# Will this change to a Trainium2 kernel pass its check?

The kernel runs 4 model parts in a row (falcon, t5enc, olmo, t5dec) on the 8 cores of one Trainium2 chip. It is written with Tile and Bass and kept as a source tree under src/, which a build step joins into one file. The check builds it, runs it in the instruction-level simulator with the race detector on, and compares the outputs with a reference. The source before the change passes.

## The change

~~~diff
--- a/src/falcon/down.py
+++ b/src/falcon/down.py
@@ -54,14 +54,14 @@
     deps = [*k.hid_ready[s], *k.ready_down[i]]
     pe = k.op(f"{tag}.{i}.{lo}", {"pe": (mm_us(width, KF), k.scoped(tag, section))}, deps, 50 + s, opens=bank)
     copied = k.op(f"{tag}.{i}.{lo}.copy", {"act": (act_us(width), lambda: None)}, [pe], 9, closes=[pe])
-    k.sent = arrived = _to_distance(k, s, i, cut, part, copied)
+    k.summed, k.sent = pe, _to_distance(k, s, i, cut, part, copied)
     add = lambda: k.nc.vector.tensor_tensor(rest[:, cut], rest[:, cut], k.recv[s][:, i - 1, cut], ALU.add)
-    return k.op(f"{tag}.{i}.{lo}.add", {"dve": (dve_us(width), k.scoped(tag, add))}, [arrived, *so_far], 50 + s)
+    return k.op(f"{tag}.{i}.{lo}.add", {"dve": (dve_us(width), k.scoped(tag, add))}, [k.sent, *so_far], 50 + s)
 def _to_distance(k, s, i, cut, part, copied):
     name, engines = f"part{s}_{i}_{cut.start}", ALL_ENGINES if i == 1 else NEAR_ENGINES
     dst = k.recv[s][:, i - 1, cut]
-    return k.exchange(name, to_distance(name, engines, i, part[:], dst), "down", [dst], [copied], 8, 6.0 if s < NS - 1 else 3.0)
-def plan_rows_to_all(k, s, ready):
+    return k.exchange(name, to_distance(name, engines, i, part[:], dst), "down", [dst], [copied], 8, 3.0)
+def plan_rows_to_all(k, s, ready, summed, sent):
     nc, tag = k.nc, f"rows{s}"
     turned = Later(lambda: k.tagged("st", (P, DC // P, P), BF16, name="rows_t"))
     def turn():
@@ -80,12 +80,12 @@
         for n in range(2):
             columns_to_all(k.ex, f"sums{s}", landing[n:P:32], k.sum_rows[s][n:P:32, :], group="rows")
         k.ex.arrive(f"sums{s}", [k.landing_sums[s]])
-    t = k.op(f"{tag}.turn", {"pe": (mm_us(P, 4), k.scoped(tag, turn))}, [ready], 49, opens="st")
+    t = k.op(f"{tag}.turn", {"pe": (mm_us(P, 4), k.scoped(tag, turn))}, [ready, summed], 49, opens="st")
     q = k.op(f"{tag}.squares", {"act": (act_us(DC), k.scoped(tag, squares))}, [ready], 8)
     o = k.op(f"{tag}.out", {"dve": (0.7, k.scoped(tag, out))}, [t, q], 5, closes=[t])
-    k.send(tag, send, [o], 5, 12.0)
-def plan_natural_rows(k, s, deps):
-    _to_rank0(k, s, slice(0, DC), deps, {0: k.final[s][:].unsqueeze(1), **{r: t[:] for r, t in k.natural[s].items()}})
+    a = k.send(tag, send, [o, sent], 5, 12.0)
+    places = {0: k.final[s][:].unsqueeze(1), **{r: t[:] for r, t in k.natural[s].items()}}
+    _to_rank0(k, s, slice(0, DC), [ready, a], places)
 def _to_rank0(k, s, cut, deps, places):
     name, width = f"natural{s}.{cut.start}", cut.stop - cut.start
     runs = sorted(places)
--- a/src/falcon/stages.py
+++ b/src/falcon/stages.py
@@ -3,7 +3,7 @@
 from src.common.planner import Planned
 from src.falcon.attention import plan_attention, plan_exchange_mix
 from src.falcon.config import DC, NB, NS
-from src.falcon.down import plan_down, plan_last_rows, plan_natural_rows, plan_rows_to_all
+from src.falcon.down import plan_down, plan_last_rows, plan_rows_to_all
 from src.falcon.mlp import plan_load_w_down, plan_load_w_up, plan_up
 from src.falcon.oproj import plan_ln2, plan_loads_o, plan_o_proj
 from src.falcon.plan import BANKS, plan
@@ -67,12 +67,11 @@
     for s in range(NS):
         for lo, width, done[s] in plan_down(k, s):
             if s < NS - 1:
-                plan_rows_to_all(k, s, done[s])
                 behind_slot(s, done[s])
             else:
                 plan_last_rows(k, s, lo, width, done[s])
         if s:
-            plan_natural_rows(k, s - 1, [done[s - 1], k.sent])
+            plan_rows_to_all(k, s - 1, done[s - 1], k.summed, k.sent)
     k.planner.run()
     k.ex.settle_all()
     tiles = (k.xT[i // 2][:, block(i % 2, 4), :] for i in range(6))
~~~

## Review

The change moves the row broadcast of each slot to after the down product of the next slot and alters one exchange lead. Who writes and reads the tiles that the moved operations touch, in lines 1 to 70 of src/falcon/down.py?

~~~text
$ cat -n src/falcon/down.py | sed -n '1,70p'
1	from src.common.config import ALU, BF16, F32, KB, P, block
2	from src.common.handover import columns_to_all, store_rows, to_rank0
3	from src.common.norms import in_two, square_sums
4	from src.common.pe import accumulate, transposes
5	from src.common.planner import Later, act_us, dve_us, mm_us
6	from src.common.routes import ALL_ENGINES, NEAR_ENGINES, lanes_to_rank0, to_distance
7	from src.falcon.config import DC, KF, NS
8	def _down_order(s):
9	    if s < NS - 1:
10	        return [(i, 0, DC) for i in (1, 2, 3, 0)]
11	    others = lambda lo, n: [(i, lo, n) for i in (1, 2, 3)]
12	    own = [(0, lo, P) for lo in range(0, DC, P)]
13	    return [*others(0, 256), own[0], *others(256, 128), *others(384, 128), *own[1:]]
14	def plan_down(k, s):
15	    rest = k.tile(f"rest{s}", [P, DC], F32, key="rest", plus=s * 2 * KB)
16	    sum_base = lambda: k.nc.vector.tensor_tensor(rest[:], k.x2[s][:], k.b_down[:], ALU.add)
17	    base = k.op(f"down{s}.base", {"dve": (0.6, k.scoped(f"down{s}", sum_base))}, [k.hid_ready[s][0]], 50 + s)
18	    got, done = {c: base for c in range(0, DC, P)}, []
19	    for n, (i, lo, width) in enumerate(_down_order(s)):
20	        bank, cut, columns = ("acc", "s0", "acc", "s1")[n % 4], slice(lo, lo + width), range(lo, lo + width, P)
21	        if s == NS - 1 and not i:
22	            bank = "pv" if lo < 2 * P else "acc"
23	        so_far = {got[c] for c in columns}
24	        if i:
25	            got.update(dict.fromkeys(columns, _plan_other(k, s, i, cut, bank, rest, so_far)))
26	        else:
27	            done.append((lo, width, _plan_own(k, s, cut, bank, rest, so_far)))
28	    return done
29	def _matmuls(k, s, i, cut, acc, f0, count):
30	    pairs = ((k.hid[s][:, f, :], k.w_down[i][f // 4][:, f % 4, cut]) for f in range(f0, f0 + count))
31	    return accumulate(k.nc, acc.opened()[:, : cut.stop - cut.start], pairs, start=f0 == 0, stop=f0 + count == KF)
32	def _plan_own(k, s, cut, bank, rest, so_far):
33	    name, width = f"down{s}.0.{cut.start}", cut.stop - cut.start
34	    acc = Later(lambda: k.tagged(bank, (P, DC), name="down"))
35	    steps = []
36	    for f0 in range(0, KF, 4):
37	        needs = [k.hid_ready[s][f0 // 4], k.ready_down[0][f0 // 4]]
38	        steps.append((f0, mm_us(width, 4), lambda f0=f0: _matmuls(k, s, 0, cut, acc, f0, 4), needs))
39	    first, prev = k.chain(name, f"down{s}", bank, steps, 50 + s)
40	    final = lambda: k.nc.vector.tensor_tensor(k.final[s][:, cut], acc[:, :width], rest[:, cut], ALU.add)
41	    cost = 0.1 + dve_us(width)
42	    return k.op(f"{name}.final", {"dve": (cost, k.scoped(f"down{s}", final))}, [prev, *so_far], 5, closes=[first])
43	def _plan_other(k, s, i, cut, bank, rest, so_far):
44	    tag, lo, width = f"down{s}", cut.start, cut.stop - cut.start
45	    acc = Later(lambda: k.tagged(bank, (P, DC), name="down"))
46	    part = k.tile(f"part{s}_{i}_{lo}", [P, width], key="part", plus=((3 * s + i - 1) * DC + lo) * 2)
47	    def section():
48	        acc.open()
49	        done = {("act", 1): [part, acc[:]], ("pe", 1): [k.hid[s], *k.w_down[i]]}
50	        with k.relay.section(f"{tag}_{i}", done) as relay:
51	            relay.step("pe", _matmuls(k, s, i, cut, acc, 0, KF))
52	            relay.wait(k.nc.scalar, "pe", 1)
53	            relay.step("act", k.nc.scalar.copy(part[:], acc[:, :width]))
54	    deps = [*k.hid_ready[s], *k.ready_down[i]]
55	    pe = k.op(f"{tag}.{i}.{lo}", {"pe": (mm_us(width, KF), k.scoped(tag, section))}, deps, 50 + s, opens=bank)
56	    copied = k.op(f"{tag}.{i}.{lo}.copy", {"act": (act_us(width), lambda: None)}, [pe], 9, closes=[pe])
57	    k.sent = arrived = _to_distance(k, s, i, cut, part, copied)
58	    add = lambda: k.nc.vector.tensor_tensor(rest[:, cut], rest[:, cut], k.recv[s][:, i - 1, cut], ALU.add)
59	    return k.op(f"{tag}.{i}.{lo}.add", {"dve": (dve_us(width), k.scoped(tag, add))}, [arrived, *so_far], 50 + s)
60	def _to_distance(k, s, i, cut, part, copied):
61	    name, engines = f"part{s}_{i}_{cut.start}", ALL_ENGINES if i == 1 else NEAR_ENGINES
62	    dst = k.recv[s][:, i - 1, cut]
63	    return k.exchange(name, to_distance(name, engines, i, part[:], dst), "down", [dst], [copied], 8, 6.0 if s < NS - 1 else 3.0)
64	def plan_rows_to_all(k, s, ready):
65	    nc, tag = k.nc, f"rows{s}"
66	    turned = Later(lambda: k.tagged("st", (P, DC // P, P), BF16, name="rows_t"))
67	    def turn():
68	        t = turned.open()
69	        transposes(nc, ((t[:, b, :], k.final[s][:, block(b)]) for b in range(DC // P)), k.const.ident[:])
70	    def squares():
~~~

Those lines show k.sent set by each remote part in line 57 and the exchange lead 6.0 or 3.0 in line 63. The rest of src/falcon/down.py was not shown. What do the row operations read and write, and which waits do they carry?

~~~text
$ cat -n src/falcon/down.py | sed -n '64,140p'
64	def plan_rows_to_all(k, s, ready):
65	    nc, tag = k.nc, f"rows{s}"
66	    turned = Later(lambda: k.tagged("st", (P, DC // P, P), BF16, name="rows_t"))
67	    def turn():
68	        t = turned.open()
69	        transposes(nc, ((t[:, b, :], k.final[s][:, block(b)]) for b in range(DC // P)), k.const.ident[:])
70	    def squares():
71	        square_sums(nc, k.turned[s][:], k.final[s][:], k.sums[s][:])
72	    def out():
73	        nc.vector.tensor_copy(k.turned[s][:].rearrange("p (b t) -> p b t", t=P), turned[:])
74	        in_two(nc.vector, k.sum_cols[s][:, 0:2], k.sums[s][:])
75	        nc.vector.transpose(k.sum_rows[s][:], k.sum_cols[s][:])
76	    def send():
77	        columns_to_all(k.ex, tag, k.xT[s][:], k.turned[s][:], group="rows")
78	        k.ex.arrive(tag)
79	        landing = k.landing_sums[s].rearrange("p (r c) -> p r c", r=8)
80	        for n in range(2):
81	            columns_to_all(k.ex, f"sums{s}", landing[n:P:32], k.sum_rows[s][n:P:32, :], group="rows")
82	        k.ex.arrive(f"sums{s}", [k.landing_sums[s]])
83	    t = k.op(f"{tag}.turn", {"pe": (mm_us(P, 4), k.scoped(tag, turn))}, [ready], 49, opens="st")
84	    q = k.op(f"{tag}.squares", {"act": (act_us(DC), k.scoped(tag, squares))}, [ready], 8)
85	    o = k.op(f"{tag}.out", {"dve": (0.7, k.scoped(tag, out))}, [t, q], 5, closes=[t])
86	    k.send(tag, send, [o], 5, 12.0)
87	def plan_natural_rows(k, s, deps):
88	    _to_rank0(k, s, slice(0, DC), deps, {0: k.final[s][:].unsqueeze(1), **{r: t[:] for r, t in k.natural[s].items()}})
89	def _to_rank0(k, s, cut, deps, places):
90	    name, width = f"natural{s}.{cut.start}", cut.stop - cut.start
91	    runs = sorted(places)
92	    def place(rank):
93	        first = max(r for r in runs if r <= rank)
94	        return places[first][:, rank - first, cut]
95	    def send():
96	        sets, piece = {name: range(1, 8)}, (k.final[s][:, cut], place)
97	        to_rank0(k.ex, sets, [piece], own=False, lanes=lanes_to_rank0(small=width <= P), group="rows")
98	    pairs = []
99	    for first in runs:
100	        end = first + places[first].shape[1]
101	        for lo, hi in ((first, min(end, 4)), (max(first, 4), end)):
102	            if lo < hi:
103	                rows = slice((2 * s + lo // 4) * P, (2 * s + lo // 4 + 1) * P)
104	                dst = k.prog.outs[0][rows, :].rearrange("p (c n) -> p c n", n=DC)
105	                pairs.append((dst[:, lo % 4 : lo % 4 + hi - lo, cut], places[first][:, lo - first : hi - first, cut]))
106	    arrived = k.send(f"gather{s}.{cut.start}", send, deps, 5, 4.0)
107	    emit = k.scoped(f"store{s}", lambda: store_rows(k.tc, pairs))
108	    k.op(f"store{s}.{cut.start}", {"sp": (0.5, emit)}, [arrived], 60)
109	def plan_last_rows(k, s, lo, width, ready):
110	    _to_rank0(k, s, slice(lo, lo + width), [ready], {0: k.rows[:]})
~~~

The same lines leave open where the row operations stand among the others. Which operations in src/falcon/stages.py come before and after the moved ones?

~~~text
$ cat -n src/falcon/stages.py | sed -n '1,80p'
1	from src.common.config import F32, KB, KD, P, block
2	from src.common.handover import NextX
3	from src.common.planner import Planned
4	from src.falcon.attention import plan_attention, plan_exchange_mix
5	from src.falcon.config import DC, NB, NS
6	from src.falcon.down import plan_down, plan_last_rows, plan_natural_rows, plan_rows_to_all
7	from src.falcon.mlp import plan_load_w_down, plan_load_w_up, plan_up
8	from src.falcon.oproj import plan_ln2, plan_loads_o, plan_o_proj
9	from src.falcon.plan import BANKS, plan
10	from src.falcon.qkv import plan_ln1_qkv
11	from src.falcon.start import plan_constants, plan_zero_scores
12	class Falcon(Planned):
13	    def __init__(self, prog):
14	        super().__init__(prog, "falcon", plan(), BANKS)
15	def up_to_hidden(k):
16	    k.w_up, k.ready_up, k.w_down, k.ready_down = {}, {}, {}, {}
17	    k.hid, k.hid_ready, k.up_read = {}, {}, {}
18	    k.h_mid = k.tile("h_mid", [P, 8, KD // 4 * P], key="h", plus=8 * KB)
19	    k.h_in = k.tile("h_in", [P, 8, KD // 2 * P])
20	    k.mix_in = [k.tile(f"mix_in{s}", [P, 8, 2, P], key="mix_in", plus=s * 4 * KB) for s in range(NS)]
21	    k.h2 = [k.tile(f"h2_{s}", [P, 4, 4, P], key="h2", plus=s * 4 * KB) for s in range(NS)]
22	    k.st2 = [k.tile(f"st2_{s}", [P, 4, 6], F32) for s in range(NS)]
23	    k.ex.open(18, [k.h_mid, k.h_in, *k.mix_in, *k.h2, *k.st2])
24	    plan_constants(k)
25	    plan_zero_scores(k)
26	    plan_ln1_qkv(k)
27	    plan_loads_o(k)
28	    k.junk = [(k.tile(f"junk{n}", [P, 512], key="junk", plus=n * KB), None) for n in range(2)]
29	    mix_src = [k.tile(f"mix_src{s}", [P, 2, 2, P], key="mix_src", plus=s * KB) for s in range(NS)]
30	    mixed = [plan_attention(k, j, mix_src[j // 2]) for j in range(NB)]
31	    sent = [plan_exchange_mix(k, s, mix_src[s], mixed[2 * s : 2 * s + 2]) for s in range(NS)]
32	    stats = [plan_o_proj(k, s, sent[s]) for s in range(NS)]
33	    k.h2_in = [plan_ln2(k, s, stats[s]) for s in range(NS)]
34	    qkv = lambda b: [k.k_done[b], k.q_done[b], k.v_done[b], k.v_done[b + 1]]
35	    plan_load_w_up(k, 0, k.x_read, 1.3, pace=k.k_done[4])
36	    plan_load_w_up(k, 2, [*k.x2_ready, k.x_done[1]], 1.4, pace=k.k_done[4])
37	    plan_load_w_up(k, 3, qkv(0) + qkv(2), 1.5, pace=k.k_done[4])
38	    plan_load_w_up(k, 1, qkv(4) + qkv(6), 1.6)
39	    for s in range(NS):
40	        after = [k.last_exp]
41	        if s:
42	            after.append(k.settle(f"settle_h2_{s - 1}", "h2", k.h2_in[s - 1], 8.0, 8.5))
43	        plan_up(k, s, [k.h2_in[s], k.o_done[2]], after)
44	    plan_load_w_down(k, 1, qkv(6), 1.7, pace=k.hid_ready[1][1])
45	    plan_load_w_down(k, 2, mixed, 1.8)
46	    plan_load_w_down(k, 3, k.up_read[3][0:1], 1.9)
47	    plan_load_w_down(k, 0, k.up_read[3][1:2], 2.0)
48	    k.planner.run()
49	    k.ex.settle_all()
50	def down_and_rows(k, guest, landing_sums):
51	    k.rows = k.tile("rows3", [P, 8, DC], key="rows", plus=3 * 8 * KB)
52	    k.final = [k.tile(f"final{s}", [P, DC], key="mix_src", plus=s * KB) for s in range(NS - 1)]
53	    k.final.append(k.rows[:, 0, :])
54	    k.turned = [k.tile(f"turned{s}", [P, DC]) for s in range(NS - 1)]
55	    k.sums = [k.tile(f"sums{s}", [P, 1], F32) for s in range(NS - 1)]
56	    k.sum_cols, k.sum_rows = ([k.tile(f"sum_{name}{s}", [P, 32]) for s in range(NS - 1)] for name in ("cols", "rows"))
57	    for cols in k.sum_cols:
58	        k.nc.gpsimd.memset(cols[:], 0.0)
59	    k.landing_sums = landing_sums()
60	    k.xT = [k.tile(f"xT{s}", [P, 8, DC], key="rows", plus=s * 8 * KB) for s in range(NS - 1)]
61	    counts = ((("nat0", 1, 7),), (("nat1", 1, 7),), (("nat2", 1, 5), ("nat2_6", 6, 1), ("nat2_7", 7, 1)))
62	    k.natural = [{first: k.tile(name, [P, n, DC]) for name, first, n in slot} for slot in counts]
63	    k.recv = [k.tile(f"recv{s}", [P, 3, DC], key="recv", plus=s * 3 * KB) for s in range(NS)]
64	    k.ex.open(33, [*k.recv, k.rows, *k.xT, *k.landing_sums, *(t for slot in k.natural for t in slot.values())])
65	    behind_slot = guest(k, k.up_read[NS - 1][3])
66	    done = {}
67	    for s in range(NS):
68	        for lo, width, done[s] in plan_down(k, s):
69	            if s < NS - 1:
70	                plan_rows_to_all(k, s, done[s])
71	                behind_slot(s, done[s])
72	            else:
73	                plan_last_rows(k, s, lo, width, done[s])
74	        if s:
75	            plan_natural_rows(k, s - 1, [done[s - 1], k.sent])
76	    k.planner.run()
77	    k.ex.settle_all()
78	    tiles = (k.xT[i // 2][:, block(i % 2, 4), :] for i in range(6))
79	    k.prog.next_x = NextX([t.rearrange("p c (b t) -> p (c b) t", t=P) for t in tiles], sums=k.landing_sums)
~~~

The lines of src/falcon/down.py name send, exchange and the planner without their definitions. The stages lines showed behind_slot as the return of guest, planned before the moved rows now. Hazards to settle: cyclic waits between banks and exchanges, exchange semaphore counts, lost waits on xT and natural tiles, bank st. How does the planner in src/common/planner.py order operations and banks?

~~~text
$ cat -n src/common/planner.py | sed -n '1,80p'
1	from src.common.config import F32
2	from src.common.order import behind
3	from src.common.program import Layer
4	def mm_us(n, count=1):
5	    return count * max(n / 1950.0 + 0.0005, 0.026)
6	def act_us(n, scaled=False):
7	    return (0.27 if scaled else 0.18) + n / 1200.0
8	def dve_us(n, rate=1):
9	    return 0.07 + n / (960.0 * rate)
10	def load_us(mbytes):
11	    return mbytes / 0.29
12	SEM_US = 0.12
13	class Op:
14	    __slots__ = ("name", "ways", "deps", "prio", "opens", "closes", "lag", "end", "seq", "engine", "last", "pace")
15	    def __init__(self, name, ways, deps, prio, opens, closes, lag, seq, pace):
16	        self.name, self.ways, self.prio, self.lag = name, ways, prio, lag
17	        self.opens = (opens,) if isinstance(opens, str) else opens or ()
18	        self.closes = [c if isinstance(c, tuple) else (c, c.opens[0]) for c in closes]
19	        self.deps = [d for d in (*deps, pace) if d is not None]
20	        self.seq, self.end, self.engine, self.last, self.pace = seq, None, None, None, pace
21	class Planner:
22	    def __init__(self, banks, pace):
23	        self.ops, self.clock, self.draw = [], {}, pace
24	        self.slots = {tag: [0.0] * n for tag, n in banks.items()}
25	        self.turn = {tag: 0 for tag in banks}
26	    def op(self, name, ways, deps=(), prio=0, opens=None, closes=(), lag=SEM_US, pace=None):
27	        one = Op(name, ways, deps, prio, opens, list(closes), lag, len(self.ops), pace)
28	        self.ops.append(one)
29	        return one
30	    def _start(self, o, eng):
31	        ready = 0.0
32	        for d in o.deps:
33	            ready = max(ready, d.end + (d.lag if d.engine != eng else 0.0))
34	        for tag in o.opens:
35	            slot = self.slots[tag][self.turn[tag]]
36	            if slot is None:
37	                return None
38	            ready = max(ready, slot)
39	        return max(ready, self.clock.get(eng, 0.0))
40	    def _pick(self, avail):
41	        first, able = {}, {}
42	        for o in avail:
43	            found = [(s + cost, s, eng) for eng, (cost, _) in o.ways.items() if (s := self._start(o, eng)) is not None]
44	            if found:
45	                _, start, eng = min(found)
46	                able.setdefault(eng, []).append((start, o))
47	                first[eng] = min(first.get(eng, start), start)
48	        assert able, "planner: every available op waits for a PSUM bank, such as " + avail[0].name
49	        eng = min(first, key=first.get)
50	        start, o = min(
51	            ((start, o) for start, o in able[eng] if start <= first[eng] + 0.02), key=lambda so: (so[1].prio, so[1].seq)
52	        )
53	        return o, eng, start
54	    def run(self):
55	        waits, users, avail, held = {}, {}, [], {}
56	        for o in self.ops:
57	            pending = [d for d in o.deps if d.end is None]
58	            for d in pending:
59	                users.setdefault(d, []).append(o)
60	            if pending:
61	                waits[o] = len(pending)
62	            else:
63	                avail.append(o)
64	        self.ops = []
65	        while avail:
66	            o, eng, start = self._pick(avail)
67	            avail.remove(o)
68	            for tag in o.opens:
69	                turn = self.turn[tag]
70	                held[o, tag], self.slots[tag][turn] = turn, None
71	                self.turn[tag] = (turn + 1) % len(self.slots[tag])
72	            cost, emit = o.ways[eng]
73	            o.engine, o.end = eng, start + cost
74	            self.clock[eng] = o.end
75	            o.last = emit()
76	            if o.pace:
77	                self.draw(o.last, o.pace.last)
78	            for opener, tag in o.closes:
79	                assert (opener, tag) in held, f"planner: {o.name} closes {opener.name}, which holds no bank"
80	                self.slots[tag][held.pop((opener, tag))] = o.end + SEM_US
~~~

The planner emits an operation after its listed dependencies, picks by start time, priority and sequence, and withholds a bank until its closing operation is emitted. What do send and exchange return, and which engine carries an exchange?

~~~text
$ cat -n src/common/planner.py | sed -n '80,131p'
80	                self.slots[tag][held.pop((opener, tag))] = o.end + SEM_US
81	            for u in users.get(o, ()):
82	                waits[u] -= 1
83	                if not waits[u]:
84	                    del waits[u]
85	                    avail.append(u)
86	        assert not waits, "planner: unreachable ops, such as " + next(iter(waits)).name
87	class Later:
88	    def __init__(self, make):
89	        self.make, self.tile = make, None
90	    def open(self):
91	        self.tile = self.make()
92	        return self.tile
93	    def opened(self):
94	        return self.open() if self.tile is None else self.tile
95	    def __getitem__(self, key):
96	        return self.tile[key]
97	class Planned(Layer):
98	    def __init__(self, prog, name, plan, tags):
99	        super().__init__(prog, name, plan)
100	        pace = lambda later, earlier: behind(self.tc, later, earlier, "pacing")
101	        self.planner = Planner({tag: len(order) for tag, order in tags.items()}, pace)
102	        self.planner.clock["sp"] = 0.9
103	        self.op = self.planner.op
104	        self.turns = {tag: self.banks(order) for tag, order in tags.items()}
105	    def tagged(self, tag, shape, dtype=F32, name=None):
106	        return self.turns[tag].next(list(shape), dtype, name or tag)
107	    def scoped(self, scope, emit):
108	        def run():
109	            with self.nc.named_scope(scope):
110	                return emit()
111	        return run
112	    def chain(self, name, scope, tag, steps, prio, after=None):
113	        first = prev = None
114	        for step, us, emit, deps in steps:
115	            ways, opens = {"pe": (us, self.scoped(scope, emit))}, None if first else tag
116	            prev = self.op(f"{name}.{step}", ways, [prev or after, *deps], prio, opens=opens)
117	            first = first or prev
118	        return first, prev
119	    def load(self, name, mbytes, loads, deps=(), prio=0, pace=None, lag=2.3, parts=False):
120	        emit = lambda: (self.stream.load_parts if parts else self.stream.load)(loads)
121	        return self.op(name, {"sp": (load_us(mbytes), emit)}, deps, prio, lag=lag, pace=pace)
122	    def send(self, name, emit, deps, prio, lag):
123	        return self.op(name, {"pool": (0.5, self.scoped(name, emit))}, deps, prio, lag=lag)
124	    def exchange(self, name, plan, group, zones, deps, prio, lag):
125	        def emit():
126	            self.ex.send(plan, group)
127	            self.ex.arrive(name, zones)
128	        return self.send(name, emit, deps, prio, lag)
129	    def settle(self, name, group, sent, us, prio):
130	        a = self.op(name + ".wait", {name: (us, lambda: None)}, [sent], lag=0.0)
131	        return self.op(name, {"pool": (0.1, self.scoped(name, lambda: self.ex.settle(group)))}, [a], prio)
~~~

Lines 122 to 128 show that a send returns an operation emitted on pool, so the lag of 3.0 or 6.0 enters the modelled start times. What semaphores and groups does src/common/exchange.py set?

~~~text
$ cat -n src/common/exchange.py | sed -n '1,75p'
1	from contextlib import ExitStack
2	import concourse.bass as bass
3	from concourse import mybir
4	from src.common.config import CHIP, ENG, N_CORES
5	from src.common.routes import ARMS, address, mask_of, rank_of
6	BY_SENDER = dict(repeat="R p f -> S p R f")
7	ROWS = dict(repeat="R p f -> S (R p) f")
8	SPREAD = dict(repeat="R (i j) f -> S (R i) (j f)", sizes={"i": 16, "j": 8})
9	TOKENS = dict(rearrange="R (S t) c -> S (t R) c")
10	TOKENS_STACKED = dict(rearrange="R (S t) c -> S (R t) c")
11	OWN_SENDS = "own sends"
12	class Group:
13	    def __init__(self, slot):
14	        self.slot, self.due, self.sources = slot, dict.fromkeys(range(N_CORES), 0), {r: [] for r in range(N_CORES)}
15	class Exchange:
16	    def __init__(self, tc):
17	        self.tc, self.cc = tc, None
18	    def open(self, slots, landing, alternate=False):
19	        self.close()
20	        self.landing, self.block = [t[:] for t in landing], ExitStack()
21	        self.cc = self.block.enter_context(
22	            self.tc.collective(
23	                replica_groups=CHIP, sems=slots, shared_outs=self.landing, alternate_barrier_sems=alternate
24	            )
25	        )
26	        self.slots, self.owed, self.groups, self.sent, self.over, self.taken = {}, {}, {}, {}, [], 0
27	    def close(self):
28	        if self.cc is not None:
29	            self.settle_all()
30	            assert self.taken == len(self.cc.sems) and not self.owed, (self.taken, list(self.owed))
31	            self.block.close()
32	            self.cc = None
33	    def land(self, *tiles):
34	        self.landing.extend(t[:] for t in tiles)
35	    def slot(self, name):
36	        if name not in self.slots:
37	            if self.over and name[0] != "settled":
38	                self.slots[name] = self.over.pop(0)
39	            else:
40	                assert self.taken < len(self.cc.sems), f"{name}: the block has {self.taken} semaphores"
41	                self.slots[name], self.taken = self.cc.sems[self.taken], self.taken + 1
42	        return self.slots[name]
43	    def reuse(self, *names):
44	        self.over += [self.slots[name] for name in names]
45	    def _group(self, name):
46	        if name not in self.groups:
47	            self.groups[name] = Group(self.slot(("settled", name)))
48	        return self.groups[name]
49	    def _owe(self, name, rank, count, aps):
50	        counts, zones = self.owed.setdefault(name, (dict.fromkeys(range(N_CORES), 0), []))
51	        counts[rank] += count
52	        zones.extend(ap for ap in aps if not any(ap is one for one in zones))
53	    def broadcast(self, name, dst, src, pattern, group=None):
54	        one = group and self._group(group)
55	        count = self.cc.remote_dma_broadcast_einops(
56	            dst, src, remote_sem=self.slot(name), local_sem=one.slot if one else None, **pattern
57	        )
58	        trigger = self.cc.last_trigger.ins
59	        self.sent.setdefault(name, []).append(trigger)
60	        self.tc.add_to_no_dep_group(OWN_SENDS, trigger)
61	        for rank in range(N_CORES):
62	            self._owe(name, rank, count, [dst])
63	            if one:
64	                one.due[rank] += self.tc.nc.gpsimd.remote_dma_broadcast_local_sem_inc
65	                one.sources[rank].append(src)
66	    def send(self, plan, group=None, then=None, engines=(ENG.Pool,), forget=False):
67	        one, seen = group and self._group(group), set()
68	        steps = {rank: plan(rank) for rank in range(N_CORES)}
69	        for rank, sends in steps.items():
70	            for name, moves in sends:
71	                self.slot(name)
72	                for lanes, _, dsts in moves:
73	                    for to, dst in dsts:
74	                        self._owe(name, to, len(lanes), [dst])
75	        for arm in self.tc.SwitchCoreId(list(engines), n=ARMS):
~~~

Lines 18 to 48 give each name its own semaphore unless freed ones stand in over, and line 30 asserts the exact count. How do arrive, settle and settle_all wait?

~~~text
$ cat -n src/common/exchange.py | sed -n '75,139p'
75	        for arm in self.tc.SwitchCoreId(list(engines), n=ARMS):
76	            rank = rank_of(arm)
77	            for name, moves in steps[rank]:
78	                transfers, taken = [], 0
79	                for lanes, src, dsts in moves:
80	                    mask = mask_of(lanes)
81	                    assert not mask & taken, (name, rank, lanes)
82	                    taken |= mask
83	                    to = []
84	                    for core, dst in dsts:
85	                        rid, pnc = address(arm, core, mask)
86	                        to.append(bass.Dst(dst, rid=rid, pnc=pnc, write_sem=self.slot(name).sem))
87	                    transfers.append(bass.RemoteDMATransfer(dma_engine_mask=mask, srcs=[src], dsts=to))
88	                    if one and rank not in seen:
89	                        one.sources[rank].append(src)
90	                sent = self.cc.remote_dma_fused(transfers, local_sem=one.slot if one else None)
91	                if forget:
92	                    self.tc.declare_no_dep(sent.ins, group=OWN_SENDS, reason="no bytes in common with them")
93	                if one and rank not in seen:
94	                    one.due[rank] += taken.bit_count()
95	            seen.add(rank)
96	            if then:
97	                then(rank)
98	    def arrive(self, name, aps=None, hold=False):
99	        counts, zones = self.owed.pop(name)
100	        assert len(set(counts.values())) == 1, (name, counts)
101	        return self.cc.wait_inc(
102	            self.slot(name), counts[0], acquire=zones if aps is None else aps, block_collective=hold
103	        )
104	    def arrive_at(self, rank, name, aps):
105	        return self.cc.wait_inc(self.slot(name), self.owed[name][0][rank], acquire=aps)
106	    def forget_owed(self, names):
107	        for name in names:
108	            self.owed.pop(name, None)
109	    def exchange(self, name, dst, src, pattern, group=None):
110	        self.broadcast(name, dst, src, pattern, group)
111	        return self.arrive(name)
112	    def settle(self, name):
113	        group = self.groups[name]
114	        due, group.due = group.due, dict.fromkeys(range(N_CORES), 0)
115	        sources, group.sources = group.sources, {r: [] for r in range(N_CORES)}
116	        if len(set(due.values())) == 1:
117	            every = []
118	            for ap in (ap for r in range(N_CORES) for ap in sources[r]):
119	                if not any(ap is one for one in every):
120	                    every.append(ap)
121	            self._settled(group, due[0], every)
122	        elif any(due.values()):
123	            for arm in self.tc.SwitchCoreId([ENG.Pool], n=ARMS):
124	                self._settled(group, due[rank_of(arm)], sources[rank_of(arm)])
125	    def _settled(self, group, count, sources):
126	        if count:
127	            self.cc.wait_inc(group.slot, count, acquire_for_writing=sources, block_collective=True)
128	    def settle_all(self, but=()):
129	        for name in self.groups:
130	            if name not in but:
131	                self.settle(name)
132	    def forget(self, name, inst):
133	        for trigger in self.sent[name]:
134	            every = mybir.DependencyQuery.ANY_SYNC
135	            self.tc.declare_no_dep(inst.ins, trigger, query=every, reason="the arrivals cover this core's own block")
136	        return inst
137	    def forget_all(self, inst):
138	        self.tc.declare_no_dep(inst.ins, group=OWN_SENDS, reason="the arrivals cover this core's own block")
139	        return inst
~~~

Lines 98 to 131 show arrive waiting on the summed count of one name, and settle waiting on a group count for writing back over the sources. The rows sends use group rows. In src/falcon/plan.py, which tile regions and banks does the falcon layer own, in particular acc, s0, s1, st, pv, rows, natural, recv and part?

~~~text
$ cat -n src/falcon/plan.py | sed -n '1,19p'
1	from src.common.arena import X_AT, Plan
2	from src.common.config import KB
3	SBUF = dict(
4	    w_up0=0, w_up1=16,
5	    x_late=0,
6	    h_in=16,
7	    w_o=32, mix_in=48,
8	    h2=64,
9	    x2=80,
10	    mix_src=88,
11	    x=92, xn=100, h=108, w_qkv=124, v=148, ka=153, qa=161, pt=169, mix=181, junk=182,
12	    w_up2=92, w_up3=108,
13	    w_down1=124, w_down2=140, recv=156, part=168, rest=181,
14	    nat0=81, nat1=116, nat2=76, nat2_6=123, nat2_7=180,
15	)
16	BANKS = dict(acc=(0, 1), s0=(2,), s1=(3,), st=(4,), pv=(6, 7))
17	def plan():
18	    fixed = {name: at * KB for name, at in SBUF.items()}
19	    return Plan({**fixed, "rows": X_AT["t5enc"]}, [(189 * KB, 204 * KB), (91 * KB, 92 * KB)])
~~~

src/falcon/plan.py places nat0 at 81, x2 at 80 and nat2 at 76 KB. Which lines of src/falcon/oproj.py create x2 and b_down and read x2?

~~~text
$ grep -rnE 'k\.x2\b|x2_|"x2|b_down =|hid\{s\}|over =|over\b' src/falcon/oproj.py
12:    nc, k.x2, k.x2_ready, k.o_done = k.nc, [], [], {}
22:    b_down = k.filled("b_down", [P, DC], on_all(k.ins["b_down"][:]))
23:    bias, k.b_down = k.load("biases", 0.25, [b_o, b_down], [k.x_done[1]], prio=1.1), b_down.tile
29:        x2 = k.tile(f"x2_{s}", [P, DC], F32, key="x2", plus=s * 2 * KB)
33:        k.x2_ready.append(k.op(f"x2_{s}", {"dve": (0.6, add)}, [loaded, bias, k.k_done[2]], 9))
34:        k.x2.append(x2)
46:    add = lambda: nc.vector.tensor_tensor(k.x2[s][:], acc[:], k.x2[s][:], ALU.add)
47:    stats = lambda: nc.vector.bn_stats(k.st2[s][:, 0, :], k.x2[s][:])
48:    a = k.op(f"{tag}.add", {"dve": (0.7, k.scoped(tag, add))}, [prev, k.x2_ready[s]], 8, closes=[first])
62:        nc.vector.tensor_scalar(xn[:], k.x2[s][:], mv[:, 0:1], rs[:], ALU.subtract, ALU.mult)
~~~

Line 29 of src/falcon/oproj.py makes x2 in F32 at 2 KB steps, so nat0 (81 to 88 KB) lies over x2_3, which down3.base reads; its order against gathers is a hazard. Where does the library's collective define wait_inc and name block_collective?

~~~text
$ grep -rnE 'def (wait_inc|remote_dma_fused|remote_dma_broadcast_einops|collective|add_to_no_dep_group|declare_no_dep)|block_collective|shared_outs|last_trigger' lib/concourse
(library or docs, not printed)
~~~

The grep points to lines 607 to 771 of lib/concourse/tile.py, where block_collective bears on whether an arrival on a semaphore of the block executes. That would change what an arrival guards. The wait_inc definition begins at line 727. When do the waits of wait_inc execute?

~~~text
$ cat -n lib/concourse/tile.py | sed -n '686,765p'
(library or docs, not printed)
~~~

Those lines of lib/concourse/tile.py say that a wait_inc on one of the block's own semaphores, not a kept one, does not execute by itself unless block_collective is set; so the old k.sent and the new a, as predecessors of the gather, set its place in the emission order and execute no wait for the landings. The order of the engines is left: src/common/program.py holds the Layer class and makes the contexts. Under which schedule does it run the program?

~~~text
$ cat -n src/common/program.py | sed -n '1,59p'
1	from contextlib import contextmanager
2	from src.common.arena import Arena, Banks, size_of
3	from src.common.config import BF16, F32, P
4	from src.common.constants import Constants
5	from src.common.exchange import Exchange
6	from src.common.order import Relay
7	from src.common.pe import keep_warm
8	from src.common.stream import Load, Stream
9	class Program:
10	    def __init__(self, tc, ins, outs, sbuf, psum):
11	        self.tc, self.nc, self.ins, self.outs = tc, tc.nc, ins, outs
12	        self.arena = Arena(sbuf, psum)
13	        self.stream, self.exchange, self.relay = Stream(tc), Exchange(tc), Relay(tc)
14	        self.const = Constants(tc.nc, self.arena)
15	        self.next_x = None
16	        self._pids = {}
17	    def pid(self, engine):
18	        if engine.engine not in self._pids:
19	            self._pids[engine.engine] = engine.partition_id()
20	        return self._pids[engine.engine]
21	@contextmanager
22	def program(tc, ins, outs):
23	    with (
24	        tc.sbuf_pool(name="arena", bufs=1) as sbuf,
25	        tc.psum_pool(name="banks", bufs=1) as psum,
26	        tc.manual_schedule(),
27	    ):
28	        prog = Program(tc, ins, outs, sbuf, psum)
29	        yield prog
30	        prog.exchange.close()
31	class Layer:
32	    def __init__(self, prog, name, plan):
33	        self.prog, self.name, self.plan = prog, name, plan
34	        self.tc, self.nc, self.const = prog.tc, prog.nc, prog.const
35	        self.stream, self.ex, self.relay = prog.stream, prog.exchange, prog.relay
36	        self.ins = {k[len(name) + 1 :]: v for k, v in prog.ins.items() if k.startswith(name + "_")}
37	        self.t = {}
38	    def tile(self, name, shape, dtype=BF16, **how):
39	        self.t[name] = self.prog.arena.tile(self.plan, name, shape, dtype, **how)
40	        return self.t[name]
41	    def tiles(self, name, count, shape, dtype=BF16, **how):
42	        return [self.tile(f"{name}{n}", shape, dtype, **how) for n in range(count)]
43	    def filled(self, name, shape, src, out=None, **how):
44	        tile = self.tile(name, shape, **how)
45	        return Load(tile, src, out and out(tile))
46	    def filled_parts(self, name, count, shape, src, key=None):
47	        place = lambda n: {} if key is None else dict(key=key, plus=n * size_of(shape, BF16))
48	        return [self.filled(f"{name}{n}", shape, src(n), **place(n)) for n in range(count)]
49	    def bank(self, name, shape, dtype=F32, n=()):
50	        index = self.plan.banks[name]
51	        self.plan.asked.add(("bank", name))
52	        for one in (n,) if isinstance(n, int) else n:
53	            index = index[one]
54	        return self.prog.arena.bank(f"{name}_b{index}", index, shape, dtype)
55	    def banks(self, order):
56	        return Banks(self.prog.arena, order)
57	    def keep_warm(self, n, bank):
58	        ps = self.prog.arena.bank(f"warm_b{bank}", bank, [P, 512])
59	        keep_warm(self.nc, n, ps[:], self.const.zeros)
~~~

The program runs under a manual schedule. The detector's landing rule was not read, and the x2 against nat0 hazard stays open.

## Verdict

1. The change plans rows s after slot s+1, adds summed and sent as predecessors, lets the natural gather follow the rows send, and lowers a modelled lag from 6.0 to 3.0.
2. Order of engines: program.py line 26 uses a manual schedule; planner.py lines 54 to 86 emit each operation after its predecessors. One emission order for all cores makes a new cycle of waits unlikely.
3. Banks: turn opens st (plan.py line 16, bank 4) and out closes it. Neither turn nor out is needed by the product behind summed, so the planner can go on.
4. Counts: exchange.py lines 35 to 42 give rows, sums and parts separate slots; no slot is added, and the rows group is settled with executed waits in settle_all. No new count is reachable.
5. Memory: final, turned, recv and part have the same addresses; squares and turn keep their data waits on final, and out reads rows_t and sums.
6. Weightiest risk: nat0 (81 to 88 KB) lies over x2_3, read by down3.base. The arrivals here, on the block's own semaphores and without block_collective, do not execute by themselves, so neither k.sent nor a proves remote reads finished. The old order had the same gap in the lines read; the new gather follows final, rows and parts on Pool, likely later. The rule that closes it was not read, so it stays open, weighed as unlikely.
7. Result: likely passes.

Forecast: passes.

## The check

~~~text
tile_stack_falcon_t5_olmo_t5dec.py: 50 modules, 3290 lines
Relative error of output 0 in the simulator: 4.741e-03
Relative error of output 1 in the simulator: 6.374e-03
Relative error of output 2 in the simulator: 7.238e-03
Relative error of output 3 in the simulator: 8.209e-03
1 passed
~~~

## What the pass rests on

The changed kernel passed. The moved broadcast of slot 2 is now planned after the parts of slot 3, so the arrival's acquire of xT is the candidate; the planner deps set the emission order. In src/t5enc/qkv.py, which engine reads the rows and the sums?

~~~text
$ cat -n src/t5enc/qkv.py | sed -n '1,45p'
1	from src.common.config import ALU, AX, CW, D, KD, P, block
2	from src.common.norms import in_two, inv_root, inv_root_act, times_rows
3	from src.common.pe import accumulate, column_to_all, project_T
4	from src.t5enc.config import DH, HEADS, RMS_EPS
5	from src.t5enc.plan import weight
6	def row_stats(e, s):
7	    two, columns = slice(2 * s, 2 * s + 2), e.sumc[s % 2]
8	    e.nc.vector.transpose(*(t.rearrange("p (r c) -> p r c", c=32) for t in (columns[:], e.sums[s])))
9	    by_tile = columns[:].rearrange("p (g r c) -> p g r c", g=2, c=32)[:, :, :, 0:2]
10	    e.nc.vector.tensor_reduce(out=e.ssx[:, two], in_=by_tile, axis=AX.XY, op=ALU.add)
11	    split = e.split[:, 4 * s : 4 * s + 4].rearrange("p (i n) -> p i n", n=2)
12	    inv_root_act(e.nc, e.rstd[:, two], e.ssx[:, two], 1.0 / D, RMS_EPS)
13	    in_two(e.nc.vector, split, e.rstd[:, two])
14	def rows_of(e, col, out_rows):
15	    e.nc.vector.transpose(e.rowf[:], col[:])
16	    for q in range(4):
17	        e.nc.gpsimd.partition_broadcast(
18	            out_rows[:, 32 * q : 32 * q + 32], e.rowf[32 * q : 32 * q + 1, :], channels=P
19	        )
20	def rstd_of(e, ssq, rstd, split=None):
21	    inv_root(e.nc, rstd, ssq, 1.0 / D, RMS_EPS, e.const.minus_half[:, 0:1])
22	    if split is not None:
23	        in_two(e.nc.gpsimd, split, rstd)
24	def row_broadcast(e, split, out_row):
25	    bank = e.next_bank()
26	    column_to_all(e.nc, bank[:, 0:P], [split[:, n : n + 1] for n in range(2)], e.const.ident[:])
27	    e.nc.vector.tensor_copy(out_row, bank[:, 0:P])
28	def project_qk(e, which, i):
29	    bank, x = e.next_bank(), lambda k: e.xT[i][:, k, :]
30	    project_T(e.nc, lambda m: bank[:, block(m)], lambda k, m: weight(e, which, k, block(m)), x)
31	    return lambda: scale_qk(e, which, i, bank)
32	def scale_qk(e, which, i, bank):
33	    nc = e.nc
34	    out = (e.qt if which == "w_q" else e.kt)[:, :, block(i)]
35	    ps = bank[:, 0 : 2 * P].rearrange("p (m t) -> p m t", m=2)
36	    if which == "w_q":
37	        rb = e.rb[:, block(i)].unsqueeze(1).broadcast_to([P, 2, P])
38	        nc.vector.scalar_tensor_tensor(out, ps[:, :, ::-1], 0.125, rb[:, :, ::-1], ALU.mult, ALU.mult)
39	    else:
40	        times_rows(nc, out, ps, e.rb[:, block(i)])
41	def project_v(e, b):
42	    bank = e.next_bank()
43	    accumulate(e.nc, bank[:, 0:CW], ((e.xT[b][:, k, :], weight(e, "w_v", k, slice(0, CW))) for k in range(KD)))
44	    values = bank[:, 0:CW].rearrange("p (h d) -> p h d", h=HEADS)
45	    return lambda: e.nc.vector.tensor_scalar(e.v[:, b, :, 0:DH], values, e.rstd[:, b : b + 1], None, ALU.mult)
~~~

The readers in the encoder must be linked to the tiles of the falcon layer. Which lines of src/t5enc assign or read xT, ssq and next_x?

~~~text
$ grep -rnE 'xT\b|\.ssq\b|next_x|wait_inc|acquire' src/t5enc
src/t5enc/stages.py:28:    e.ssq = [e.tile(f"ssq_in{n}", [P, 8 * 32 * len(SSQ_GROUPS[n])]) for n in range(3)]
src/t5enc/stages.py:29:    for ssq in e.ssq:
src/t5enc/stages.py:31:    return [ssq[:, 0 : 8 * 32] for ssq in e.ssq]
src/t5enc/stages.py:40:    nc.gpsimd.memset(e.ssq[3][:], 0.0)
src/t5enc/stages.py:49:        own_blocks(e.nc.gpsimd, e.xres[:, :, block(i)], e.xT[i], e.prog.pid(e.nc.gpsimd))
src/t5enc/stages.py:52:    e.ex.open(24, [*e.mix, *e.ssq, e.own])
src/t5enc/stages.py:66:    e.prog.next_x = NextX([e.rows[i][:].rearrange("p r c -> p (r c)") for i in range(N_NEXT)], e.own)
src/t5enc/stages.py:67:    e.prog.next_x.behind = e.hid_all[NT - 1][:]
src/t5enc/plan.py:92:    e.ssq.append(t("ssq_in3", [8 * 32 * len(SSQ_GROUPS[3])]))
src/t5enc/plan.py:96:    e.xT, e.sums = e.prog.next_x.rows, e.prog.next_x.sums
src/t5enc/ffn.py:38:        done["mul", 3] = [e.ssq[ssq_group(i + 1)], e.sst[(i + 1) % 2]]
src/t5enc/qkv.py:29:    bank, x = e.next_bank(), lambda k: e.xT[i][:, k, :]
src/t5enc/qkv.py:43:    accumulate(e.nc, bank[:, 0:CW], ((e.xT[b][:, k, :], weight(e, "w_v", k, slice(0, CW))) for k in range(KD)))
src/t5enc/oproj.py:32:        landing = e.ssq[n][:].rearrange("p (r c) -> p r c", r=8)
src/t5enc/oproj.py:34:        e.ex.arrive(f"ssq{n}", [e.ssq[n][:]])
src/t5enc/oproj.py:39:    view = e.ssq[n][:].rearrange("p (r k c) -> p r k c", r=8, c=32)
~~~

A wait that executes nothing may have to name a buffer, as lines 752 to 753 of lib/concourse/tile.py hint. What does that function do with its acquire list?

~~~text
$ cat -n lib/concourse/tile.py | sed -n '765,844p'
(library or docs, not printed)
~~~

Lines 797 to 805 of lib/concourse/tile.py pass acquire and acquire_for_writing to remote_wait_inc; whether an empty list is refused was not shown. Lines 29 and 43 of src/t5enc/qkv.py read xT in PE products. Does the encoder still read safely when the rows arrival names recv instead of xT?

The change sends the rows of slot 2 after the parts of slot 3. The planner dependencies ready, summed and sent give issue order; the arrival of rows with xT in acquire makes the products of project_qk and project_v wait for all landings. If the marker announces the same count on recv, whose reads were issued earlier, nothing holds the products for xT. The kernel should likely stop with RaceCondition on an xT tile between a remote write and a PE read.

~~~diff
--- a/src/falcon/down.py
+++ b/src/falcon/down.py
@@ -75,7 +75,7 @@
         nc.vector.transpose(k.sum_rows[s][:], k.sum_cols[s][:])
     def send():
         columns_to_all(k.ex, tag, k.xT[s][:], k.turned[s][:], group="rows")
-        k.ex.arrive(tag)
+        k.ex.arrive(tag, [k.recv[s][:]])
         landing = k.landing_sums[s].rearrange("p (r c) -> p r c", r=8)
         for n in range(2):
             columns_to_all(k.ex, f"sums{s}", landing[n:P:32], k.sum_rows[s][n:P:32, :], group="rows")
~~~

The build should succeed. In the run the race detector should likely report RaceCondition on xT, from remote row writes against encoder reads; less likely the read check reports uninitialized or conflicting bytes first.

~~~text
tile_stack_falcon_t5_olmo_t5dec.py: 50 modules, 3290 lines
E   concourse.bass_interp.WorkerRaceCondition: Worker process crashed during simulation: 1 (exit code 1), 5 (exit code 1), 6 (exit code 1), 7 (exit code 1), 8 (exit code 1)
E   Worker 1 raised bass_rust.RaceCondition: Multi-core race on xT0_6811: prior op issued by core 0, current op issued by core 0 (detected on core 0)
E   READ(xT0_6811) without proper synchronization with prior op WRITE(xT0_6811) that updates collective_8_88 to 64, but this READ only waited on collective_8_88 >= 48.
E   Prior Instruction I-8654 :  PL RemoteDMABroadcastHostgenTriggerAnt wait:S[monotonic_255]>=R[Pool_monotonic_255_cnt] out=[dt.bfloat16@xT0_6811_set:[[4096, 128], [1, 4096]]] in=[dt.bfloat16@turned0_6790_set:[[512, 128], [1, 512]]] contiguous_bytes=1024 remote_sem=133 remote_sem_name=collective_8_88 local_sem_update=SyncUpdate(sync_type='semaphore', id=132, ant_name='collective_7_88', update_mode='sem-add-imm', update_value=16, update_reg=None) src_stride_d=0 src_stride_i=262144 src_stride_j=0 dst_stride_s=1024 dst_stride_i=262144 dst_stride_j=0 dim_i=128 dim_j=1 dst_shared=False cce=0 cce_dtype=0 replica_group_size=8 port_peer_only=False  layer=timed_kernel/falcon_stages__down_and_rows/rows0
E   Current Instruction I-15028 :  PE Matmult wait:S[DMAHOSTGEN1_88]>=16 out=[dt.float32@ring_b5_15027_set:[[512, 128], [1, 128]]] in=[dt.bfloat16@xT0_6811_set:[[4096, 128], [1, 128]], dt.bfloat16@w_k0_6832_set:[[2048, 128], [1, 128]]] start_tensor_calc=True stop_tensor_calc=False tile_size=(128, 128) tile_position=(0, 0) ldweights=False  layer=timed_kernel/t5enc_stages__start
E   Prior WRITE AP: PhysicalAccessPattern(ap=[[4096, 128], [1, 512]], offset=0, dtype=dt.bfloat16, dynamic_ap_info=None, memref='xT0_6811', memsetref='xT0_6811_set', shape_register=None, bass_ap=None)
E   Current READ AP: PhysicalAccessPattern(ap=[[4096, 128], [1, 128]], offset=0, dtype=dt.bfloat16, dynamic_ap_info=None, memref='xT0_6811', memsetref='xT0_6811_set', shape_register=None, bass_ap=None)
E   Shadow view of prior WRITE:855
E   Shadow view of current READ:1591
E   Prior Instruction Traceback:
E     File "test_sim_stack_falcon_t5_olmo_t5dec.py", line 1161, in test_tile_stack_falcon_t5_olmo_t5dec
E       _rtest()
E     File "test_sim_stack_falcon_t5_olmo_t5dec.py", line 867, in test_tile_stack_falcon_t5_olmo_t5dec
E       _ret = tile_stack_falcon_t5_olmo_t5dec_kernel(tc, ins, outs)
E     File "src/main.py:10, in tile_stack_falcon_t5_olmo_t5dec_kernel
E       schedule__run_layers(tc, ins, outs)
E     File "src/schedule.py:35, in schedule__run_layers
E       stage(layers[name], *(schedule__partial(work, layers[guest]) for guest, work in guests))
E     File "src/falcon/stages.py:75, in falcon_stages__down_and_rows
E       k.planner.run()
E     File "src/common/planner.py:75, in run
E       o.last = emit()
E     File "src/common/planner.py:110, in run
E       return emit()
E     File "src/falcon/down.py:77, in send
E       common_handover__columns_to_all(k.ex, tag, k.xT[s][:], k.turned[s][:], group="rows")
E     File "src/common/handover.py:9, in common_handover__columns_to_all
E       ex.broadcast(name, x, src, common_exchange__BY_SENDER, group)
E     File "src/common/exchange.py:55, in broadcast
E       count = self.cc.remote_dma_broadcast_einops(
E     File "concourse/tile.py", line 989, in remote_dma_broadcast_einops
E     File "concourse/bass.py", line 830, in remote_dma_broadcast_einops
E   Current Instruction Traceback:
E     File "test_sim_stack_falcon_t5_olmo_t5dec.py", line 1161, in test_tile_stack_falcon_t5_olmo_t5dec
E       _rtest()
E     File "test_sim_stack_falcon_t5_olmo_t5dec.py", line 867, in test_tile_stack_falcon_t5_olmo_t5dec
E       _ret = tile_stack_falcon_t5_olmo_t5dec_kernel(tc, ins, outs)
E     File "src/main.py:10, in tile_stack_falcon_t5_olmo_t5dec_kernel
...
E     File "src/common/pe.py:5, in common_pe__accumulate
E       last = nc.tensor.matmul(
E   caused by RuntimeError: in instruction I-15028: OpDebugInfo(OpDebugInfoData { op_name: None, tensorizer_id: None, filename: Some("tile_stack_falcon_t5_olmo_t5dec.py"), lineno: Some(367), bass_funcname: Some("common_pe__accumulate"), kernel_name: Some("test_tile_stack_falcon_t5_olmo_t5dec:timed_kernel/t5enc_stages__start"), 
E   (The other workers' errors are in this exception's `raised`, and on stderr.)
1 failed
~~~

## Why

In src/falcon/down.py, send() broadcasts turned into xT, and arrive(tag) announces that count with xT in acquire. The change plans this send behind the next slot's parts and leaves the pairing of broadcast and arrival intact; the changed kernel passed. With recv[s] named instead of xT, the run stopped with RaceCondition, as forecast: a PE Matmult in the encoder's start read xT0 having waited for collective_8_88 >= 48, while the broadcast's write raises it to 64. The runs do not isolate the effect of summed, of sent, of the gather's new place or of the lag, nor show what guards x2_3 under nat0. In these runs the encoder's products held while the rows arrival named xT, and one of their reads of xT0 raced when it named recv.

Read before the verdict: src/falcon/down.py:1-70, src/falcon/down.py:64-140, src/falcon/stages.py:1-80, src/common/planner.py:1-80, src/common/planner.py:80-131, src/common/exchange.py:1-75, src/common/exchange.py:75-139, src/falcon/plan.py:1-19, lib/concourse/tile.py:686-765, src/common/program.py:1-59.
